# Will this change to a Trainium2 kernel pass its check?

The kernel runs 3 model parts in a row (nemotron, olmoe, olmo) on the 8 cores of one Trainium2 chip. It is written with Tile and Bass and kept as a source tree under src/, which a build step joins into one file. The check builds it, runs it in the instruction-level simulator with the race detector on, and compares the outputs with a reference. The source before the change passes.

## The change

~~~diff
--- a/src/common/stream.py
+++ b/src/common/stream.py
@@ -9,6 +9,7 @@
     into: object = None
     piece: int | None = None
 SHORT = 2048
+PORTION = 4096
 class Loads(list):
     def take(self, area, name, src, piece=None):
         tile = area.tile([*src.shape], BF16, name)
@@ -18,6 +19,14 @@
         return self.take(area, name, weights.rearrange("(p k) c -> p k c", k=n), piece)
 def short(loads):
     return [one._replace(piece=SHORT) for one in loads]
+def portions(load, limit):
+    into, src = load.tile[:] if load.into is None else load.into, load.src
+    row = 2
+    for n in into.shape[2:]:
+        row *= n
+    step = max(1, limit // row)
+    cuts = [slice(k, min(k + step, into.shape[1])) for k in range(0, into.shape[1], step)]
+    return [load._replace(src=src[:, cut], into=into[:, cut]) for cut in cuts]
 class Stream:
     def __init__(self, tc):
         self.tc, self.issued = tc, 0
@@ -26,8 +35,10 @@
     def aside(self, loads):
         for one in loads:
             self.tc.nc.scalar.dma_start(out=one.tile[:] if one.into is None else one.into, in_=one.src)
-    def issue(self, name, loads, after=()):
-        sync, done, count = self.tc.nc.sync, {}, Counter()
+    def issue(self, name, loads, after=(), ahead=None):
+        sync, done, count, under_way = self.tc.nc.sync, {}, Counter(), []
+        if ahead:
+            loads = [cut for one in loads for cut in ([one] if isinstance(one, list) else portions(one, PORTION))]
         with self.tc.tile_critical(name=f"load_{name}", done=done) as section:
             for entry in loads:
                 together = entry if isinstance(entry, list) else [entry]
@@ -35,11 +46,14 @@
                 self.issued += 1
                 if count[lane]:
                     sync.wait_ge(lane, count[lane])
+                if ahead and len(under_way) >= ahead:
+                    sync.wait_ge(*under_way.pop(0))
                 for one in together:
                     into = one.tile[:] if one.into is None else one.into
                     cut = {} if one.piece is None else {"max_dma_last_dim": one.piece}
                     sync.dma_start(out=into, in_=one.src, **cut).then_inc(lane, 16)
                 count[lane] += 16 * len(together)
+                under_way.append((lane, count[lane]))
                 landed = {one.tile[:].tensor.name: one.tile for one in together}
                 done[lane, count[lane]] = self.latest[lane] = [*landed.values()]
         wait_for(self.tc, section, after, "DMA engines reserved for the exchange")
--- a/src/nemotron/schedule.py
+++ b/src/nemotron/schedule.py
@@ -30,7 +30,7 @@
         attention.attention(L)
 def project_and_share(L):
     second_head = L.exchange.sends_into(L.heads[1].mix.every)
-    L.stream.issue("nemotron_second", weights.up_proj(L, (0, 6, 8), (1, 0, 2), (1, 2, 4)), after=second_head)
+    L.stream.issue("nemotron_second", weights.up_proj(L, (0, 6, 8), (1, 0, 1)), after=second_head)
     norm2.gains2(L)
     oproj.project_out(L)
     area = L.area("x2")
@@ -38,7 +38,7 @@
     L.part = Box("part", [2, 2, T], BF16, L.mid, L.mid, stacked=True)
     with L.exchange.block(NO + 1, [box.every for box in (*L.x2, L.part)], barrier="x2"):
         last = oproj.send_x2(L)
-    cuts = [(1, 4, 6), (1, 6, 8)] + [(2, r, r + 2) for r in range(0, CORES, 2)]
+    cuts = [(1, 1, 2)] + [(1, r, r + 2) for r in range(2, CORES, 2)] + [(2, r, r + 2) for r in range(0, CORES, 2)]
     L.stream.issue("nemotron_third", weights.up_proj(L, *cuts) + weights.down_proj(L), after=[last])
 def up_projection(L):
     L.keep_warm("up")
--- a/src/olmoe/config.py
+++ b/src/olmoe/config.py
@@ -18,7 +18,7 @@
 SCORE_SCALE = 0.088388348
 NEG = -1.0e30
 BARRIER = "olmoe"
-WARM = {"x": 6, "gain": 1, "rms": 6, "q": 6, "sums": 8, "rows": 16, "x2": 40, "up": 8, "hidden": 46}
+WARM = {"x": 6, "gain": 1, "rms": 6, "q": 0, "sums": 8, "rows": 16, "x2": 40, "up": 8, "hidden": 46}
 SHARDS = {name: BY_COLUMN for name in ("w_q", "w_k", "w_v")} | {
     "w_o": BY_ROW, "g_qn": BY_ENTRY, "g_kn": BY_ENTRY, "w_gate": BY_MATRIX, "w_up": BY_MATRIX,
     "w_down": ("core_a", None, ("core_b", "hbm")),
--- a/src/olmoe/schedule.py
+++ b/src/olmoe/schedule.py
@@ -16,7 +16,7 @@
     L.stream.issue("olmoe_q_k", [weights.row_loads(L)] + short(L.attention_loads[:2]))
 def second_loads(L, x):
     L.gate_up = {}
-    L.stream.issue("olmoe_first", L.attention_loads[2:] + weights.gate_up_loads(L, 0), after=x.sent)
+    L.stream.issue("olmoe_first", L.attention_loads[2:] + weights.gate_up_loads(L, 0), after=x.sent, ahead=2)
 def attend(L, x):
     L.sums = Box("sums", [2, T], F32, L.attention, L.inbox, stacked=True)
     L.x2 = L.inbox.tile([T, D], BF16, "x2")
@@ -44,14 +44,14 @@
         L.keep_warm("sums")
         attention.norm_factors(L)
         attention.attend(L)
-        L.stream.issue("olmoe_gate", weights.gate_up_loads(L, 1, ("w_gate",)))
+        L.stream.issue("olmoe_gate", weights.gate_up_loads(L, 1, ("w_gate",)), ahead=2)
         outproj.send_partial_rows(L)
         constants.spread_gates(L)
         constants.spread_expert_gain(L)
         routing.assign_slots(L)
         routing.slots_on_partitions(L)
         overflow.count_tokens(L)
-        L.stream.issue("olmoe_up", weights.gate_up_loads(L, 1, ("w_up",)))
+        L.stream.issue("olmoe_up", weights.gate_up_loads(L, 1, ("w_up",)), ahead=2)
         L.keep_warm("rows")
         outproj.send_residual_rows(L, x)
         L.keep_warm("x2")
@@ -67,7 +67,7 @@
     experts.gather_tokens(L)
     experts.token_rms(L)
     experts.gate_up_half(L, 0, wait=lambda: None)
-    L.stream.issue("olmoe_down", weights.down_loads(L))
+    L.stream.issue("olmoe_down", weights.down_loads(L), ahead=2)
     routing.slot_scales(L)
     experts.gate_up_half(L, 1, wait=lambda: L.keep_warm("up"))
     experts.hidden_rows(L)
~~~

## Review

The diff rewrites Stream.issue in src/common/stream.py with an ahead limit, a portions cutter and an under_way list of semaphore waits. What do the lanes, the counts and the done map look like in the whole file, and which loads share one lane?

~~~text
$ cat -n src/common/stream.py | sed -n '1,75p'
1	from collections import Counter
2	from typing import NamedTuple
3	from src.common.base import BF16
4	from src.common.order import wait_for
5	LANES = 10
6	class Load(NamedTuple):
7	    tile: object
8	    src: object
9	    into: object = None
10	    piece: int | None = None
11	SHORT = 2048
12	class Loads(list):
13	    def take(self, area, name, src, piece=None):
14	        tile = area.tile([*src.shape], BF16, name)
15	        self.append(Load(tile, src, piece=piece))
16	        return tile
17	    def matrix(self, area, name, weights, n, piece=None):
18	        return self.take(area, name, weights.rearrange("(p k) c -> p k c", k=n), piece)
19	def short(loads):
20	    return [one._replace(piece=SHORT) for one in loads]
21	class Stream:
22	    def __init__(self, tc):
23	        self.tc, self.issued = tc, 0
24	        self.lanes = [tc.alloc_semaphore(f"lane{k}") for k in range(LANES)]
25	        self.latest = {}
26	    def aside(self, loads):
27	        for one in loads:
28	            self.tc.nc.scalar.dma_start(out=one.tile[:] if one.into is None else one.into, in_=one.src)
29	    def issue(self, name, loads, after=()):
30	        sync, done, count = self.tc.nc.sync, {}, Counter()
31	        with self.tc.tile_critical(name=f"load_{name}", done=done) as section:
32	            for entry in loads:
33	                together = entry if isinstance(entry, list) else [entry]
34	                lane = self.lanes[self.issued % LANES]
35	                self.issued += 1
36	                if count[lane]:
37	                    sync.wait_ge(lane, count[lane])
38	                for one in together:
39	                    into = one.tile[:] if one.into is None else one.into
40	                    cut = {} if one.piece is None else {"max_dma_last_dim": one.piece}
41	                    sync.dma_start(out=into, in_=one.src, **cut).then_inc(lane, 16)
42	                count[lane] += 16 * len(together)
43	                landed = {one.tile[:].tensor.name: one.tile for one in together}
44	                done[lane, count[lane]] = self.latest[lane] = [*landed.values()]
45	        wait_for(self.tc, section, after, "DMA engines reserved for the exchange")
~~~

The file showed counts that start at zero in each section, lanes taken from a running issued number, and done plus latest listing whole tiles per lane count. Who else uses latest, issue, lanes or done in src/, and what loads with into exist?

~~~text
$ grep -rnE '\.latest|\.issue\(|\.lanes|done=|tile_critical|Load\(|Loads\(|\.aside\(|into=|LANES' src
src/nemotron/schedule.py:16:    L.stream.issue("nemotron_first", [*loads, weights.second_norm(L)])
src/nemotron/schedule.py:33:    L.stream.issue("nemotron_second", weights.up_proj(L, (0, 6, 8), (1, 0, 2), (1, 2, 4)), after=second_head)
src/nemotron/schedule.py:42:    L.stream.issue("nemotron_third", weights.up_proj(L, *cuts) + weights.down_proj(L), after=[last])
src/nemotron/weights.py:11:    L.stream.issue("nemotron_x", [Load(tile, x[b], into=tile[0:TH]) for b, tile in enumerate(L.x)])
src/nemotron/weights.py:20:    L.stream.aside(
src/nemotron/weights.py:21:        [Load(L.g1, g_a, into=L.g1[:].rearrange("p (b c) -> p b c", b=XB)), Load(L.b_row, b_a, into=L.b_row[0:XB])]
src/nemotron/weights.py:22:        + [Load(L.trig, src, into=L.trig[i * TQ : (i + 1) * TQ]) for i, src in enumerate(angles)]
src/nemotron/weights.py:28:    return [Load(rows, source[name], into=rows[:, i, :]) for i, name in enumerate(("g_m", "b_m"))]
src/nemotron/weights.py:30:    kv, q, loads = L.area("kv"), L.area("q"), Loads()
src/nemotron/weights.py:38:    area, w_o, loads = L.area("o"), L.ins["w_o"].rearrange("(r h p) f -> h p r f", r=CORES, h=HEADS), Loads()
src/nemotron/weights.py:42:    w_up, loads = L.ins["w_up"].rearrange("(r n p) f -> n p r f", r=CORES, n=NO), Loads()
src/nemotron/weights.py:48:    area, w_down, loads = L.area("down"), L.ins["w_down"].rearrange("(i p) f -> p i f", p=128), Loads()
src/common/stream.py:5:LANES = 10
src/common/stream.py:6:class Load(NamedTuple):
src/common/stream.py:12:class Loads(list):
src/common/stream.py:15:        self.append(Load(tile, src, piece=piece))
src/common/stream.py:24:        self.lanes = [tc.alloc_semaphore(f"lane{k}") for k in range(LANES)]
src/common/stream.py:25:        self.latest = {}
src/common/stream.py:31:        with self.tc.tile_critical(name=f"load_{name}", done=done) as section:
src/common/stream.py:34:                lane = self.lanes[self.issued % LANES]
src/common/stream.py:44:                done[lane, count[lane]] = self.latest[lane] = [*landed.values()]
src/common/pipeline.py:23:        return self.tc.tile_critical(name=name or self.stage, done=done)
src/olmoe/overflow.py:63:                L.stream.aside([Load(w, L.ins[n][e].rearrange("(c p j) f -> c p j f", c=2, j=8)[c])])
src/olmoe/overflow.py:80:            L.stream.aside([Load(w, src, into=w[:, 0:4])])
src/olmoe/schedule.py:16:    L.stream.issue("olmoe_q_k", [weights.row_loads(L)] + short(L.attention_loads[:2]))
src/olmoe/schedule.py:19:    L.stream.issue("olmoe_first", L.attention_loads[2:] + weights.gate_up_loads(L, 0), after=x.sent)
src/olmoe/schedule.py:47:        L.stream.issue("olmoe_gate", weights.gate_up_loads(L, 1, ("w_gate",)))
src/olmoe/schedule.py:54:        L.stream.issue("olmoe_up", weights.gate_up_loads(L, 1, ("w_up",)))
src/olmoe/schedule.py:70:    L.stream.issue("olmoe_down", weights.down_loads(L))
src/olmoe/weights.py:10:        return Load(L.rows[name], src)
src/olmoe/weights.py:15:    loads += [Load(L.gqk_row, ins[g][:].unsqueeze(0), into=L.gqk_row[:, i]) for i, g in enumerate(("g_qn", "g_kn"))]
src/olmoe/weights.py:20:    area, loads = L.area("qkvo"), Loads()
src/olmoe/weights.py:27:    loads = Loads()
src/olmoe/weights.py:34:    area, loads, L.w_down = L.area("down"), Loads(), {}
src/olmo/schedule.py:38:    L.stream.issue("olmo_q", [weights.row_loads(L)] + short(L.qkv_loads[:1]))
src/olmo/schedule.py:41:    L.stream.issue("olmo_early_keys", loads, after=halves.sent)
src/olmo/schedule.py:44:    L.stream.issue("olmo_cache", loads)
src/olmo/schedule.py:67:    L.stream.issue("olmo_gate_up", weights.w_o_gate_up_loads(L))
src/olmo/schedule.py:74:    L.stream.issue("olmo_down", weights.down_loads(L))
src/olmo/weights.py:10:        loads += [Load(L.row_b, ins[name][:, :], into=L.row_b[:, k, 64 * h : 64 * h + 64]) for h in range(2)]
(47 lines in all)
~~~

The file passes done to tile_critical, and the meaning of done is not defined in it. Where in lib/concourse is tile_critical defined?

~~~text
$ grep -rnE 'tile_critical|\bdone\b' lib/concourse
(library or docs, not printed)
~~~

The grep in src/ was cut at 40 of 47 lines, so users of latest outside common/stream.py stay possible. The definition of tile_critical was pointed to at lib/concourse/tile_rust.pyi line 849. What does its contract say of done when one tile is listed under several counts, and of the semaphores' values between sections?

~~~text
$ cat -n lib/concourse/tile_rust.pyi | sed -n '845,915p'
(library or docs, not printed)
~~~

The grep for Load( pointed to src/olmoe/weights.py lines 10 to 34 for the lists that the diff issues with ahead=2. What shapes have the tiles?

~~~text
$ cat -n src/olmoe/weights.py | sed -n '1,60p'
1	from src.common.base import BF16
2	from src.common.rows import ROWS
3	from src.common.stream import Load, Loads
4	from src.olmoe.config import DC, HL, KT, X, XC, XT
5	def row_loads(L):
6	    ins, area = L.ins, L.area("rows")
7	    L.rows = {}
8	    def rows16(name, shape, src):
9	        L.rows[name] = area.tile([ROWS, *shape], BF16, f"rows_{name}")
10	        return Load(L.rows[name], src)
11	    by_eight = "(a j) f -> a (j f)"
12	    loads = [rows16("g_a", [128], ins["g_a"].rearrange("(a f) -> a f", a=ROWS))]
13	    loads += [rows16(name, [8 * 64], ins[name].rearrange(by_eight, a=ROWS)) for name in ("cos", "sin")]
14	    L.gqk_row = area.tile([1, 2, DC], BF16, "gqk_row")
15	    loads += [Load(L.gqk_row, ins[g][:].unsqueeze(0), into=L.gqk_row[:, i]) for i, g in enumerate(("g_qn", "g_kn"))]
16	    loads.append(rows16("gates", [8 * X], ins["gates"].rearrange(by_eight, a=ROWS)))
17	    loads.append(rows16("g_m", [2, 64], ins["g_m"].rearrange("(c a f) -> a c f", c=2, a=ROWS)))
18	    return loads
19	def attention_loads(L):
20	    area, loads = L.area("qkvo"), Loads()
21	    L.w_q, L.w_k, L.w_v = (loads.matrix(area, name, L.ins[name], KT) for name in ("w_q", "w_k", "w_v"))
22	    L.w_o = loads.take(area, "w_o", L.ins["w_o"].rearrange("(h p) c -> p h c", h=HL))
23	    return loads
24	def gate_up_loads(L, c, names=("w_gate", "w_up")):
25	    if "w_gate" in names:
26	        L.gate_up_area = L.area("second" if c else "first")
27	    loads = Loads()
28	    for n in names:
29	        source = L.ins[n].rearrange("x (c p j) f -> x c p j f", c=2, j=8)
30	        for e in range(XC):
31	            L.gate_up[n, e, c] = loads.take(L.gate_up_area, f"{n}{e}_{c}", source[e, c])
32	    return loads
33	def down_loads(L):
34	    area, loads, L.w_down = L.area("down"), Loads(), {}
35	    for x in range(XT):
36	        src = L.ins["w_down"][x].rearrange("(p k) d -> p k d", k=4)
37	        n = 4 if x < XT - 1 else 2
38	        for i in range(0, 4, n):
39	            tile = loads.take(area, f"w_down{x}_{i}", src[:, i : i + n])
40	            L.w_down |= {(x, i + j): tile[:, j] for j in range(n)}
41	    return loads
~~~

The grep for issue( pointed to src/olmoe/schedule.py lines 16 to 70. In which order stand the five issues, the exchanges and the keep_warm stages there?

~~~text
$ cat -n src/olmoe/schedule.py | sed -n '1,80p'
1	from src.common.base import BF16, F32
2	from src.common.constants import clear
3	from src.common.exchange import Box
4	from src.common.handover import Handover
5	from src.common.stream import short
6	from src.olmoe import attention, constants, experts, finish, outproj, overflow, routing, weights
7	from src.olmoe.config import BARRIER, D, DC, DT, F, T, TEAM
8	from src.olmoe.down import down
9	def receive(L):
10	    return Handover(L.exchange, L.area("x"), [T, D], "x")
11	def prepare(L):
12	    constants.make_constants(L)
13	    constants.finish_constants(L)
14	def first_loads(L):
15	    L.attention_loads = weights.attention_loads(L)
16	    L.stream.issue("olmoe_q_k", [weights.row_loads(L)] + short(L.attention_loads[:2]))
17	def second_loads(L, x):
18	    L.gate_up = {}
19	    L.stream.issue("olmoe_first", L.attention_loads[2:] + weights.gate_up_loads(L, 0), after=x.sent)
20	def attend(L, x):
21	    L.sums = Box("sums", [2, T], F32, L.attention, L.inbox, stacked=True)
22	    L.x2 = L.inbox.tile([T, D], BF16, "x2")
23	    L.parts = L.inbox.tile([128, D], BF16, "parts")
24	    with L.exchange.block(3, [L.sums.every, L.parts, L.x2], barrier=BARRIER):
25	        L.keep_warm("x")
26	        constants.spread_input_gain(L)
27	        L.keep_warm("gain")
28	        attention.transpose_x(L, x)
29	        attention.input_rms(L, x)
30	        L.keep_warm("rms")
31	        L.ps_qk, L.ps_v = L.psum.tile([T, 2, DC], F32), L.psum.tile([T, DC], F32)
32	        L.st = L.attention.tile([T, 2], F32, "st")
33	        attention.project(L, L.ps_qk[:, 0], L.w_q)
34	        L.keep_warm("q")
35	        attention.row_sum(L, 0)
36	        attention.project(L, L.ps_qk[:, 1], L.w_k)
37	        attention.row_sum(L, 1)
38	        attention.rotation_tables(L)
39	        attention.send_row_sums(L)
40	        attention.rotate(L)
41	        attention.project(L, L.ps_v[:], L.w_v)
42	        attention.value_rows(L)
43	        attention.raw_scores(L)
44	        L.keep_warm("sums")
45	        attention.norm_factors(L)
46	        attention.attend(L)
47	        L.stream.issue("olmoe_gate", weights.gate_up_loads(L, 1, ("w_gate",)))
48	        outproj.send_partial_rows(L)
49	        constants.spread_gates(L)
50	        constants.spread_expert_gain(L)
51	        routing.assign_slots(L)
52	        routing.slots_on_partitions(L)
53	        overflow.count_tokens(L)
54	        L.stream.issue("olmoe_up", weights.gate_up_loads(L, 1, ("w_up",)))
55	        L.keep_warm("rows")
56	        outproj.send_residual_rows(L, x)
57	        L.keep_warm("x2")
58	def multiply_experts(L, rows):
59	    L.hid_all = L.area("team").tile([128, TEAM, F], BF16, "hid_all")
60	    overflow.overflow(L)
61	    area = L.area("full")
62	    L.full = [[area.tile([T, DT], BF16, f"full{t}{m}") for m in range(TEAM)] for t in range(2)]
63	    halves = [t for team in L.full for t in team]
64	    for t in halves:
65	        clear(L.nc.gpsimd, t[:])
66	    L.exchange.open(2 + TEAM, [L.hid_all, rows.tile, *halves], barrier=BARRIER)
67	    experts.gather_tokens(L)
68	    experts.token_rms(L)
69	    experts.gate_up_half(L, 0, wait=lambda: None)
70	    L.stream.issue("olmoe_down", weights.down_loads(L))
71	    routing.slot_scales(L)
72	    experts.gate_up_half(L, 1, wait=lambda: L.keep_warm("up"))
73	    experts.hidden_rows(L)
74	    experts.exchange_hidden(L)
75	    L.keep_warm("hidden")
76	    down(L)
77	def finish_layer(L, rows):
78	    finish.hand_over(L, rows)
79	    finish.collect(L)
80	    L.exchange.close()
~~~

Stub line 854 gives the type of done, not its rules. Cuts at 4096 bytes can add lane turns to a list, so hazards are: a reader that waits for one cut of a tile, a lane cleared or reused while old readers still wait, and sync blocking behind such a wait. Which docs lines state the rules of done and of counts across sections?

~~~text
$ grep -rnE 'done=|done\[|`done|tile_critical.*done|done.*tile_critical' docs
(library or docs, not printed)
~~~

The grep pointed to 02-tile.md lines 118 to 160, where a tile listed under several keys counts as finished once all are reached and values count from section entry. What do the rules say of body waits and of sections that share semaphores?

~~~text
$ cat -n docs/trainium-docs/programming-models/02-tile.md | sed -n '116,178p'
(library or docs, not printed)
~~~

Lines 145 to 157 showed that a tile under several keys ends with all of them, and that counts carry over sections; lines 21, 22 and 31 of src/olmoe/weights.py give three-axis tiles, which portions cuts along axis 1 where they are issued with ahead. Which places do the changed nemotron ranges get in up_proj, and does width 1 fit?

~~~text
$ cat -n src/nemotron/weights.py | sed -n '1,62p'
1	from src.common.base import BF16, CORES
2	from src.common.constants import LN_EXP, clear
3	from src.common.stream import Load, Loads
4	from src.nemotron.config import D, DOWN_CUTS, HEADS, KT, NO, ROT, T, TH, TQ, XB, XC
5	def by_partition(w):
6	    return w.rearrange("(b p c) f -> p b c f", b=XB, p=128)
7	def load_inputs(L):
8	    nc, ins, x_area, early = L.nc, L.ins, L.area("x"), L.area("early")
9	    L.x = [x_area.tile([TH + 1, 2, D // XB], BF16, f"x{b}") for b in range(XB)]
10	    x = ins["x"].rearrange("(a p) (b f) -> b p a f", p=TH, b=XB)
11	    L.stream.issue("nemotron_x", [Load(tile, x[b], into=tile[0:TH]) for b, tile in enumerate(L.x)])
12	    L.b_row = early.tile([128, D // XB], BF16, "b_row")
13	    L.trig = early.tile([2 * TQ, T // TQ, ROT], BF16, "trig")
14	    L.trig2 = early.tile([2 * TQ, T // TQ, 2, ROT], BF16, "trig2")
15	    L.junk = early.tile([TH, 1024], BF16, "junk")
16	    clear(nc.vector, L.b_row[:])
17	    L.g1 = L.attention.tile([128, KT], BF16, "g1")
18	    g_a, b_a = ins["g_a"][:].rearrange("(b p c) -> p b c", b=XB, p=128), ins["b_a"][:].rearrange("(b f) -> b f", b=XB)
19	    angles = [ins[name].rearrange("(q s) f -> q s f", q=TQ) for name in ("cos", "sin")]
20	    L.stream.aside(
21	        [Load(L.g1, g_a, into=L.g1[:].rearrange("p (b c) -> p b c", b=XB)), Load(L.b_row, b_a, into=L.b_row[0:XB])]
22	        + [Load(L.trig, src, into=L.trig[i * TQ : (i + 1) * TQ]) for i, src in enumerate(angles)]
23	    )
24	    nc.scalar.preload_act_table_set(LN_EXP)
25	def second_norm(L):
26	    L.gb2_rows = rows = L.mid.tile([KT, 2, 128], BF16, "gb2_rows")
27	    source = {name: L.ins[name][:].rearrange("(k p) -> k p", p=128) for name in ("g_m", "b_m")}
28	    return [Load(rows, source[name], into=rows[:, i, :]) for i, name in enumerate(("g_m", "b_m"))]
29	def k_q_v(L):
30	    kv, q, loads = L.area("kv"), L.area("q"), Loads()
31	    w_k, w_q, w_v = (by_partition(L.ins[name]) for name in ("w_k", "w_q", "w_v"))
32	    cuts = [divmod(4 * k, XC) for k in range(KT // 4)]
33	    L.w_k = [loads.take(kv, f"w_k{b}", w_k[:, b]) for b in range(XB)]
34	    L.w_q = [loads.take(q, f"w_q{k}", w_q[:, b, c : c + 4]) for k, (b, c) in enumerate(cuts)]
35	    L.w_v = [loads.take(kv, f"w_v{b}", w_v[:, b]) for b in range(XB)]
36	    return loads
37	def out_proj(L):
38	    area, w_o, loads = L.area("o"), L.ins["w_o"].rearrange("(r h p) f -> h p r f", r=CORES, h=HEADS), Loads()
39	    L.w_o = [loads.take(area, f"w_o{h}", w_o[h]) for h in range(HEADS)]
40	    return loads
41	def up_proj(L, *cuts):
42	    w_up, loads = L.ins["w_up"].rearrange("(r n p) f -> n p r f", r=CORES, n=NO), Loads()
43	    for n, lo, hi in cuts:
44	        tile = loads.take(L.up, f"w_up{n}_{lo}", w_up[n][:, lo:hi])
45	        L.w_up |= {(n, r): tile[:, r - lo] for r in range(lo, hi)}
46	    return loads
47	def down_proj(L):
48	    area, w_down, loads = L.area("down"), L.ins["w_down"].rearrange("(i p) f -> p i f", p=128), Loads()
49	    L.w_down = []
50	    for g, cuts in enumerate(DOWN_CUTS):
51	        columns = w_down[:, :, g * 1024 : (g + 1) * 1024]
52	        L.w_down.append([loads.take(area, f"w_down{g}_{lo}", columns[:, lo:hi]) for lo, hi in zip(cuts, cuts[1:])])
53	    return loads
~~~

Lines 42 to 45 give w_up tiles by any lo and hi; the old and the new cut lists both cover (1, 0) to (1, 7) and (2, 0) to (2, 7), and map every r in between. What do keep_warm with the changed count 0 and wait_for do, and which lines read w_up?

~~~text
$ grep -rnE 'def keep_warm|WARM|warm\[|def wait_for|add_manual_dep|no_sync_barrier|L\.up\b|w_up\b|\.warm|nc\.sync\b' src
src/nemotron/config.py:27:WARM = {"x": 80, "c": 6, "halves": 5, "heads": 4, "last_head": 10, "w_o": 26, "up": 44}
src/nemotron/config.py:28:SHARDS = {name: BY_COLUMN for name in ("w_q", "w_k", "w_v", "w_o", "w_up")} | {"w_down": BY_ROW}
src/nemotron/schedule.py:14:    L.w_up = {}
src/nemotron/plan.py:3:from src.nemotron.config import WARM
src/nemotron/plan.py:39:    idle_matmuls, idle_columns = WARM, 128
src/nemotron/weights.py:42:    w_up, loads = L.ins["w_up"].rearrange("(r n p) f -> n p r f", r=CORES, n=NO), Loads()
src/nemotron/weights.py:44:        tile = loads.take(L.up, f"w_up{n}_{lo}", w_up[n][:, lo:hi])
src/nemotron/weights.py:45:        L.w_up |= {(n, r): tile[:, r - lo] for r in range(lo, hi)}
src/nemotron/ffn.py:15:        (ps, c0), w = where[f], L.w_up[n, r][:, f * 128 : (f + 1) * 128]
src/common/handover.py:20:                tc.nc.sync.dma_start(out=out, in_=src)
src/common/layer.py:12:        self.warm = Warm(tc.nc, self.constants)
src/common/layer.py:21:        self.stream, self.exchange, self.warm = program.stream, program.exchange, program.warm
src/common/layer.py:35:    def keep_warm(self, name, behind=None):
src/common/layer.py:40:            self.warm(self.idle_matmuls[name], ps, self.idle_columns, behind)
src/common/stream.py:30:        sync, done, count = self.tc.nc.sync, {}, Counter()
src/common/order.py:2:def wait_for(tc, inst, others, reason):
src/common/order.py:5:        tc.add_manual_dep(inst, one.ins.name, info, reason=reason)
src/common/order.py:14:    sp = tc.nc.sync
src/olmoe/experts.py:37:    for n, (ps, w) in enumerate(((L.ps_g, "w_gate"), (L.ps_u, "w_up"))):
src/olmoe/config.py:21:WARM = {"x": 6, "gain": 1, "rms": 6, "q": 6, "sums": 8, "rows": 16, "x2": 40, "up": 8, "hidden": 46}
src/olmoe/config.py:23:    "w_o": BY_ROW, "g_qn": BY_ENTRY, "g_kn": BY_ENTRY, "w_gate": BY_MATRIX, "w_up": BY_MATRIX,
src/olmoe/overflow.py:60:        for n in ("w_gate", "w_up"):
src/olmoe/schedule.py:54:        L.stream.issue("olmoe_up", weights.gate_up_loads(L, 1, ("w_up",)))
src/olmoe/plan.py:3:from src.olmoe.config import WARM
src/olmoe/plan.py:35:    idle_matmuls = WARM
src/olmoe/weights.py:24:def gate_up_loads(L, c, names=("w_gate", "w_up")):
src/olmo/config.py:27:PIECE = {"w_o": 4096, ("w_up", 1): 4096, ("w_up", 3): 8192}
src/olmo/config.py:28:WARM = {"keys": 5, "a": 28, "b": 27, "z": 12, "y": 3}
src/olmo/config.py:29:SHARDS = {name: BY_COLUMN for name in ("w_q", "w_k", "w_v", "w_o", "w_gate", "w_up")}
src/olmo/mlp.py:11:        for row, w in ((0, L.w_gate), (64, L.w_up)):
src/olmo/plan.py:3:from src.olmo.config import WARM
src/olmo/plan.py:30:    idle, idle_matmuls = "flips", WARM
src/olmo/weights.py:29:    L.w_gate, L.w_up = [], []
src/olmo/weights.py:31:        for name, chunks, area in (("w_gate", L.w_gate, gates), ("w_up", L.w_up, ups if k < 2 else late_ups)):
src/olmo/out.py:21:    for n, queue in enumerate((nc.sync, nc.scalar)):
~~~

The grep pointed to src/common/layer.py lines 35 to 40, where the count goes to Warm, and to src/common/order.py lines 2 to 14, where manual dependencies and an sp engine appear. What does Warm do for a count of 0, what is written to ps, and what kind of dependency does sync get?

~~~text
$ grep -rnE '[Ww]arm|idle|behind|\bsp\b|sp\.|info|range\(n|range\(count|times|\bps\b|start=' src/common
src/common/base.py:20:    return [rows[:, k::n] for k in (range(n) if ks is None else ks)]
src/common/layer.py:4:from src.common.matmul import Warm
src/common/layer.py:12:        self.warm = Warm(tc.nc, self.constants)
src/common/layer.py:17:    idle = "idle"
src/common/layer.py:18:    idle_matmuls, idle_columns = {}, 512
src/common/layer.py:21:        self.stream, self.exchange, self.warm = program.stream, program.exchange, program.warm
src/common/layer.py:35:    def keep_warm(self, name, behind=None):
src/common/layer.py:36:        own = f"idle_{name}"
src/common/layer.py:37:        at = own if f"{self.name}.{own}" in self.arena.plan.banks else self.idle
src/common/layer.py:38:        if self.idle_matmuls[name]:
src/common/layer.py:39:            ps = getattr(self, at).tile([128, 512], F32, "warm") if at in self.rings else self.bank(at)
src/common/layer.py:40:            self.warm(self.idle_matmuls[name], ps, self.idle_columns, behind)
src/common/arena.py:73:    def tile(self, shape, dtype, name="ps"):
src/common/order.py:3:    info = mybir.DependencyInfo(mybir.DependencyClass.Sync, mybir.DependencyReason.DATA)
src/common/order.py:5:        tc.add_manual_dep(inst, one.ins.name, info, reason=reason)
src/common/order.py:14:    sp = tc.nc.sync
src/common/order.py:15:    sp.keepalive_nop([sp.lower_ap(t[:]) for t in landed])
src/common/order.py:16:    sp.clobber_nop([sp.lower_ap(t[:]) for t in sent])
src/common/rows.py:11:def spread(nc, ps, spreader, rows):
src/common/rows.py:12:    chain(nc, ps, [(spreader[:, j], rows[:, j]) for j in range(EACH)])
src/common/rows.py:13:def to_all_partitions(nc, ps, ones, row):
src/common/rows.py:14:    chain(nc, ps, [(ones, row)])
src/common/rows.py:15:def to_columns(nc, ps, rows, one):
src/common/rows.py:17:        chain(nc, ps[:, k : k + 1], [(rows[:, k, :], one)])
src/common/matmul.py:1:def product(nc, out, lhsT, rhs, start=True, stop=True, packed=False):
src/common/matmul.py:3:    return nc.tensor.matmul(out, lhsT=lhsT, rhs=rhs, start=start, stop=stop, **check)
src/common/matmul.py:4:def chain(nc, out, pairs, start=True, stop=True, packed=False):
src/common/matmul.py:9:def split(nc, places, lhsT, rhs, start=False, stop=False):
src/common/matmul.py:16:        product(nc, place, lhsT, rhs, start=k == 0, packed=True)
src/common/matmul.py:19:        product(nc, place, source, ident, start=k == 0, stop=False, packed=True)
src/common/matmul.py:22:class Warm:
src/common/matmul.py:25:    def __call__(self, n, ps, columns=512, behind=None):
src/common/matmul.py:27:        if behind is not None:
src/common/matmul.py:28:            product(self.nc, ps[:, :8], zeros[: behind.shape[0], :128], behind)
src/common/matmul.py:29:        for _ in range(n):
src/common/matmul.py:30:            product(self.nc, ps[:, :columns], zeros[:, :128], zeros[:, :columns])
src/common/exchange.py:116:    def chain(self, out, tile, pairs, start=True, stop=True, packed=False):
src/common/pipeline.py:7:def transposed(nc, turn, out, ps, sources, ident):
src/common/pipeline.py:8:    done = transpose_all(nc, [ps[:, k] for k in range(len(sources))], sources, ident)
src/common/pipeline.py:9:    move(nc, turn, out, ps)
(43 lines in all)
~~~

Layer.py lines 38 to 40 and matmul.py lines 25 to 30 show that a count of 0 skips both the PSUM tile and the matmuls, so it writes nothing. Still open is where the nemotron up area lies, and whether a plan names w_up tiles or an idle_q bank. Which lines place them?

~~~text
$ grep -rnE '"up"|\bup=|idle_|w_up[0-9]|def area|\.area = |"x2"|Area\(|Ring\(|under=|place\(|tile_pool|alloc_sbuf|free|"q":|release' src
src/nemotron/config.py:27:WARM = {"x": 80, "c": 6, "halves": 5, "heads": 4, "last_head": 10, "w_o": 26, "up": 44}
src/nemotron/schedule.py:36:    area = L.area("x2")
src/nemotron/schedule.py:39:    with L.exchange.block(NO + 1, [box.every for box in (*L.x2, L.part)], barrier="x2"):
src/nemotron/schedule.py:44:    L.keep_warm("up")
src/nemotron/constants.py:12:    L.gb = {k: (L.keep if k == "up" else L.attention).tile([128, 128], BF16, f"gb_{k}") for k in ("k", "q", "v", "up")}
src/nemotron/constants.py:36:    nc.gpsimd.memset(L.gb["up"][:], 0.0)
src/nemotron/plan.py:8:    "q": Span(34560, 18432),
src/nemotron/plan.py:10:    "up": Span(71424, 55296),
src/nemotron/plan.py:18:    "x2": Span(12288, 9216, ("u",)),
src/nemotron/plan.py:24:    "resid": Span(12288, 1536, ("x2",)),
src/nemotron/plan.py:27:    "idle_x": 7, "idle_c": 7, "c_row": 6, "xt": (0, 1, 2, 3, 4, 5, 6), "b_a": 7, "idle_halves": 6,
src/nemotron/plan.py:30:    "scores": (1, 0, 7), "probs": (1, 0, 7), "mixed": (5, 6, 3), "idle_heads": 2, "idle_last_head": 2, "c_bc": 4,
src/nemotron/plan.py:31:    "gb2": 3, "x2": (3, 4, 6), "sums": 5, "idle_w_o": 7, "tot": 7, "rep2": 4,
src/nemotron/plan.py:32:    "idle_up": 6, "up": (0, 1, 2, 5, 6), "gains_up": 3,
src/nemotron/plan.py:38:    areas = ("keep", "mid", "attention", "up", "hidden", "sums")
src/nemotron/plan.py:39:    idle_matmuls, idle_columns = WARM, 128
src/nemotron/ffn.py:8:    banks = [L.bank("up", k) for k in range(5)]
src/nemotron/ffn.py:23:    gb = L.gb["up"][:, 0 : 2 * FF_T].rearrange("p (f i) -> p f i", i=2)
src/nemotron/ffn.py:41:    gr = gain_rows(L, "up")
src/nemotron/qkv.py:42:    gr = (L.keep if name == "up" else L.attention).tile([128, 128], BF16, f"gr_{name}")
src/nemotron/oproj.py:13:    L.x2_ps = [L.bank("x2", n) for n in range(NO)]
src/common/layer.py:18:    idle_matmuls, idle_columns = {}, 512
src/common/layer.py:31:    def area(self, span):
src/common/layer.py:36:        own = f"idle_{name}"
src/common/layer.py:38:        if self.idle_matmuls[name]:
src/common/layer.py:40:            self.warm(self.idle_matmuls[name], ps, self.idle_columns, behind)
src/common/arena.py:26:        full(layer, name): span._replace(over=tuple(full(layer, one) for one in span.over))
src/common/arena.py:79:    def area(self, name):
src/common/arena.py:80:        return Area(self.sbuf, name, self.plan.spans[name])
src/common/arena.py:86:        return Ring(self, name)
src/common/stream.py:20:    return [one._replace(piece=SHORT) for one in loads]
src/common/exchange.py:85:            piece.place(me), piece.mine, remote_sem=slot, local_sem=sent and sent.slot, pid=to.pnc,
src/common/exchange.py:89:        reach, out = engines(arm, me, 0), piece.place(me)
src/build.py:20:    return SRC.parent / (module.replace(".", "/") + ".py")
src/build.py:47:        self.prefix = "" if name == "src.main" else name.removeprefix("src.").replace(".", "_") + "__"
src/build.py:181:    def place(name):
src/build.py:186:                place(x)
src/build.py:191:            place(name)
src/build.py:195:        where.append((len(out), name.replace(".", "/") + ".py"))
src/olmoe/config.py:21:WARM = {"x": 6, "gain": 1, "rms": 6, "q": 6, "sums": 8, "rows": 16, "x2": 40, "up": 8, "hidden": 46}
(45 lines in all)
~~~

The last grep gave up its own span, at 71424 with 55296 bytes in src/nemotron/plan.py line 10, and no plan line among those printed names a w_up tile; the listing was cut at 40 of 45 lines. What occupies those bytes before up was not shown. Sync versus exchange order also stayed unread. Does the check on the changed kernel show any of these risks?

## Verdict

1. The change cuts olmoe loads into portions, makes sync wait for the load two places back, splits the nemotron w_up tile of (1, 0) and (1, 1), moves its second half and the tile of (1, 2) and (1, 3) to a later section, and sets the q warm count to 0.
2. Partial reads: each tile was listed under one lane count, and a tile whose load is cut into several portions is now listed under several. The Tile page says such a tile is finished when all keys are reached. The cuts of axis 1 run to its end, on source and target alike.
3. Lane counts: the wait on a reused lane stays (stream.py lines 36 to 37). The new wait takes a count that was already issued, in the same section. To the body's own wait_ge on a listed semaphore Tile adds that semaphore's count at entry.
4. Deadlock weighs most: sync now stops for more completions inside a section. Each awaited load was issued earlier on sync, so the wait needs nothing behind it. The exchange code and other sync users, such as handover.py line 20, were not opened, so this stays partly open, likely harmless.
5. Nemotron: before and after, the cuts cover (1, 0) to (2, 7) in the same order. Widths sum alike, so the up area holds the same bytes. weights.py line 45 maps each r, and ffn.py line 15 looks up by (n, r). Earlier owners of those bytes were not read; Tile or the arena likely orders them.
6. Warm count 0: layer.py line 38 skips tile and matmuls, so nothing is left half written. The change likely passes.

Forecast: passes.

## The check

~~~text
tile_stack_nemotron_olmoe_olmo_b.py: 50 modules, 2651 lines
Relative error of output 0 in the simulator: 6.282e-03
Relative error of output 1 in the simulator: 7.243e-03
Relative error of output 2 in the simulator: 8.837e-03
1 passed
~~~

## What the pass rests on

The check showed a pass with relative errors of 6.282e-03, 7.243e-03 and 8.837e-03; it did not show why. Each cut of a tile now has its own lane count, so what readers wait for depends on which counts are listed with that tile. What happens when a tile is listed under its first count in a section, with later counts listed without it?

The done entry of each cut in Stream.issue names the whole tile, and by the Tile page a tile listed under more than one key counts as finished once every one of those keys is reached. That guards matmuls on weights such as w_v and w_gate against cuts still in flight. With the tile named under its first count and left out of later ones, a reader waits for that count alone. It should then read rows of axis 1 while a later cut writes them, or before it does: likely a RaceCondition, or else an uninitialized read.

~~~diff
--- a/src/common/stream.py
+++ b/src/common/stream.py
@@ -55,6 +55,7 @@
                 count[lane] += 16 * len(together)
                 under_way.append((lane, count[lane]))
                 landed = {one.tile[:].tensor.name: one.tile for one in together}
-                done[lane, count[lane]] = self.latest[lane] = [*landed.values()]
+                listed = {tile[:].tensor.name for tiles in done.values() for tile in tiles}
+                done[lane, count[lane]] = self.latest[lane] = [tile for key, tile in landed.items() if key not in listed]
         wait_for(self.tc, section, after, "DMA engines reserved for the exchange")
 
~~~

The build should succeed, and the simulator run should fail with a RaceCondition between a load of an olmoe weight tile cut on sync and a tensor-engine read of that tile; an uninitialized read of such a tile is the second likeliest outcome.

~~~text
tile_stack_nemotron_olmoe_olmo_b.py: 50 modules, 2652 lines
E   concourse.bass_interp.WorkerRaceCondition: Worker process crashed during simulation: 1 (exit code 1), 2 (exit code 1), 4 (exit code 1), 5 (exit code 1), 6 (exit code 1), 7 (exit code 1), 8 (exit code 1)
E   Worker 1 raised bass_rust.RaceCondition: Single-core race (core 0)
E   READ(w_v_2328) without proper synchronization with prior op WRITE(w_v_2328) that updates lane3 to 80, but this READ only waited on lane3 >= 64. The prior op is SDMA packets on HWDGE queue of SP (qSPDynamicHW) engines 0,1,2,3,4,5,6,7,8,9,10,11,12,13,14,15 (#50 on engine 0).
E   Prior Instruction I-3060 :  SP DMACopy wait:S[lane3]>=64 out=[dt.bfloat16@w_v_2328_set+2048:[[4096, 128], [1, 2048]]] in=[dt.bfloat16@olmoe_w_v_set+2048:[[4096, 128], [1, 2048]]] queue=qSPDynamicHW mode=Copy oob_is_err=True cce_op=AluOpType.bypass single_packet=False ant_dge_precooked=True  update:S[lane3]+=16 layer=timed_kernel
E   Current Instruction I-3356 :  PE Matmult out=[dt.float32@ps_3273_set:[[256, 128], [1, 256]]] in=[dt.bfloat16@w_v_2328_set+2048:[[4096, 128], [1, 256]], dt.bfloat16@xT_3235_set+1024:[[2048, 128], [1, 128]]] start_tensor_calc=False stop_tensor_calc=False tile_size=(128, 128) tile_position=(0, 0) ldweights=False  layer=timed_kernel
E   Prior WRITE AP: PhysicalAccessPattern(ap=[[4096, 128], [1, 2048]], offset=2048, dtype=dt.bfloat16, dynamic_ap_info=None, memref='w_v_2328', memsetref='w_v_2328_set', shape_register=None, bass_ap=None)
E   Current READ AP: PhysicalAccessPattern(ap=[[4096, 128], [1, 256]], offset=2048, dtype=dt.bfloat16, dynamic_ap_info=None, memref='w_v_2328', memsetref='w_v_2328_set', shape_register=None, bass_ap=None)
E   Shadow view of prior WRITE:1556
E   Shadow view of current READ:1736
E   Prior Instruction Traceback:
E     File "test_sim_stack_nemotron_olmoe_olmo_b.py", line 1161, in test_tile_stack_nemotron_olmoe_olmo_b
E       _rtest()
E     File "test_sim_stack_nemotron_olmoe_olmo_b.py", line 867, in test_tile_stack_nemotron_olmoe_olmo_b
E       _ret = tile_stack_nemotron_olmoe_olmo_b_kernel(tc, ins, outs)
E     File "src/main.py:21, in tile_stack_nemotron_olmoe_olmo_b_kernel
E       schedule__run(common_layer__Program(tc, ins, outs, arena))
E     File "src/schedule.py:21, in schedule__run
E       olmoe_schedule__second_loads(second, x)
E     File "src/olmoe/schedule.py:19, in olmoe_schedule__second_loads
E       L.stream.issue("olmoe_first", L.attention_loads[2:] + olmoe_weights__gate_up_loads(L, 0), after=x.sent, ahead=2)
E     File "src/common/stream.py:54, in issue
E       sync.dma_start(out=into, in_=one.src, **cut).then_inc(lane, 16)
E   Current Instruction Traceback:
E     File "test_sim_stack_nemotron_olmoe_olmo_b.py", line 1161, in test_tile_stack_nemotron_olmoe_olmo_b
E       _rtest()
E     File "test_sim_stack_nemotron_olmoe_olmo_b.py", line 867, in test_tile_stack_nemotron_olmoe_olmo_b
E       _ret = tile_stack_nemotron_olmoe_olmo_b_kernel(tc, ins, outs)
E     File "src/main.py:21, in tile_stack_nemotron_olmoe_olmo_b_kernel
E       schedule__run(common_layer__Program(tc, ins, outs, arena))
E     File "src/schedule.py:23, in schedule__run
E       olmoe_schedule__attend(second, x)
E     File "src/olmoe/schedule.py:41, in olmoe_schedule__attend
E       olmoe_attention__project(L, L.ps_v[:], L.w_v)
E     File "src/olmoe/attention.py:21, in olmoe_attention__project
E       common_matmul__chain(L.nc, out, [(L.xT[:, i], w[:, i]) for i in range(olmoe_config__KT)])
E     File "src/common/matmul.py:7, in common_matmul__chain
E       last = common_matmul__product(nc, out, lhsT, rhs, start and k == 0, stop and k == len(pairs) - 1, packed)
E     File "src/common/matmul.py:3, in common_matmul__product
E       return nc.tensor.matmul(out, lhsT=lhsT, rhs=rhs, start=start, stop=stop, **check)
E   caused by RuntimeError: in instruction I-3356: OpDebugInfo(OpDebugInfoData { op_name: None, tensorizer_id: None, filename: Some("tile_stack_nemotron_olmoe_olmo_b.py"), lineno: Some(159), bass_funcname: Some("common_matmul__product"), kernel_name: Some("test_tile_stack_nemotron_olmoe_olmo_b:timed_kernel"), 
E   (The other workers' errors are in this exception's `raised`, and on stderr.)
1 failed
~~~

## Why

In src/common/stream.py, issue with ahead set cuts loads along axis 1 and gives each cut its own count on a lane semaphore; done lists the whole tile under each of these counts. The page 02-tile.md takes a tile under several keys of done= as finished once all are reached. The changed kernel passed. When a tile was listed only under its first count in a section, worker 1 raised RaceCondition: a PE matmul read w_v after waiting on lane3 only for 64, while the SP DMA that writes its half at offset 2048 raises lane3 to 80. The runs do not isolate the ahead waits, the nemotron w_up split or the q count of 0. In these runs the kernel passed where each load's count listed the tile it wrote, and raced where a later cut's count left w_v out.

Read before the verdict: src/common/stream.py:1-75, lib/concourse/tile_rust.pyi:845-915, src/olmoe/weights.py:1-60, src/olmoe/schedule.py:1-80, docs/trainium-docs/programming-models/02-tile.md:116-178, src/nemotron/weights.py:1-62.
